# Will this change to a Trainium2 kernel pass its check?

The kernel runs 3 model parts in a row (dino, conformer, roberta) on the 8 cores of one Trainium2 chip. It is written with Tile and Bass and kept as a source tree under src/, which a build step joins into one file. The check builds it, runs it in the instruction-level simulator with the race detector on, and compares the outputs with a reference. The source before the change passes.

## The change

~~~diff
--- a/src/dino/project.py
+++ b/src/dino/project.py
@@ -76,7 +76,7 @@
 def prefetch(k):
     k.enter("project")
     n = k.left("w_gate", 1) + EARLY_PIECES
-    k.stream.burst(n, depth=lambda i: 3 if i < 7 else 4, after=k.chunk_stored)
+    k.stream.burst(n, depth=lambda i: 3 if i < 7 else 2 if i < 12 else 3 if i < 16 else 4, after=k.chunk_stored)
 class ProjectSteps(Steps):
     def __init__(self, k):
         self.k, self.scaled = k, None
--- a/src/roberta/steps.py
+++ b/src/roberta/steps.py
@@ -75,12 +75,11 @@
             "t": lambda: norm.transpose(n),
         }[kind]()
 FIRST = """
-    TA0 cA0@a TA1 cA1 kA0 TA2 cA2@a exp TA3 cA3 kA1 kA2 kA3 KeA0@a KeA1 qA0 qA1 TB0 cB0@a TB1 cB1 qA2 TB2 cB2@a TB3 cB3 qA3
-    QeA0@a QeA1 rt0
-    kB0 kB1 kB2 kB3 KeB0@a KeB1 rt1 rsA rsB qB0 qB1 qB2 qB3 QeB1@a QeB0@a VA0 SA1 MA1 SA0 VB0 VA1 VB1 VB2 mTA1 MA0 mTA0 mcA0
-    SB0 MB0 STA0 PA0 mcA1@a VB3 VA2 VA3 VeA@a STA1 PA1 SB1 VeB PVA0 DA0 mTB0 mcB0 PVA1 RA1 xTA0 xcA0@a STB0 PB0 DA1 RA0
-    xTA1 xcA1 OA10 OA11 uA1@a OA0 OA1 uA0@a MB1 mTB1 mcB1 PVB0 STB1 PB1 DB0 xTB0 xcB0@a z2 PVB1 DB1 aA1
-    RB1 z1 w14 xTB1 xcB1@a OB10 OB11 uB1@a RB0 OB0 OB1 uB0@a aA0 gA@e nA0 gelu tA0 nA1 tA1 eA4@a tA2 eA0 eA6
+    TA0 cA0@a TA1 cA1 kA0 TA2 cA2@a exp TA3 cA3 kA1 kA2 kA3 KeA0 KeA1@a qA0 qA1 TB0 cB0@a TB1 cB1 qA2 TB2 cB2@a TB3 cB3 qA3
+    QeA0 QeA1@a rt0 rt1 kB0 kB1 kB2 kB3 KeB0 KeB1@a rsA rsB qB0 qB1 qB2 qB3 QeB0 QeB1@a VA0 SA0 MA0 SA1 MA1 VB0 VA1 VB1 VA2
+    mTA0 mcA0@a mTA1 mcA1 VB2 STA0 PA0 STA1 VA3 VeA@a PA1 VB3 VeB SB0 SB1 PVA0 DA0 PVA1 DA1 RA1 RA0 xTA0 xcA0@a xTA1 xcA1
+    MB0 MB1 OA10 OA11 uA1@a OA0 OA1 uA0@a mTB0 mTB1 mcB0 mcB1 RB1 RB0 STB0 PB0 STB1 PB1 PVB0 DB0 w14 PVB1 DB1
+    aA1 xTB0 xcB0@a xTB1 xcB1 OB10 OB11 uB1@a OB0 OB1 uB0@a aA0 gA@e nA0 gelu tA0 nA1 tA1 eA4@a tA2 eA0 eA6
     eA1 eA7 eA2 eA3 upA ry eA5@a yA0 yA1 yA2 geA4 geA5 geA6 geA0 geA1 geA7 yA3 geA12 geA8 geA9 geA2 geA3 geA13
     geA10 geA14 geA15 geA11
 """
--- a/src/roberta/traffic.py
+++ b/src/roberta/traffic.py
@@ -32,10 +32,13 @@
     half_a = lambda y: y.rearrange("(t h p) d -> h p t d", t=TEXTS, h=2)[0]
     k.y.landed((("rows", 0, 0, None), 0, half_a))
     k.y.store((0, half_a))
+    first, last = LAST_PARTS
     landing = {ch: ROWS.index((1, ch)) for ch in LAST_PARTS}
     of_text = lambda t, ch: lambda y: y[256 * t + P : 256 * t + 2 * P, col(ch)]
+    of_two = lambda t, ch: lambda y: y.rearrange("(t h p) d -> h p t d", t=TEXTS, h=2)[1][:, t::2, col(ch)]
     k.y.landed(*((("rows", 1, ch, t), landing[ch], of_text(t, ch)) for ch in LAST_PARTS for t in range(TEXTS)))
     k.ex.settle(*k.program.sections.values())
-    for texts, queue in (((1, 3), ENG.Activation), ((0, 2), ENG.SP)):
-        k.y.store(*((landing[ch], of_text(t, ch)) for ch in LAST_PARTS for t in texts), queue=queue)
+    for t, queue in ((1, ENG.Activation), (0, ENG.SP)):
+        parts = of_two(t, first), of_text(t, last), of_text(t + 2, last)
+        k.y.store(*zip((landing[first], landing[last], landing[last]), parts), queue=queue)
 
~~~

## Review

The diff changes three places: burst depths in src/dino/project.py, the FIRST order in src/roberta/steps.py, and the last stores in src/roberta/traffic.py. The roberta order is the largest change. How does src/roberta/steps.py turn the names in FIRST into calls, and what do @a and @e select?

~~~text
$ cat -n src/roberta/steps.py | sed -n '1,80p'
1	from src.common.names import ACTF
2	from src.common.norm import INVERSE_ROOT
3	from src.common.steps import Steps
4	from src.roberta.attention import Attention
5	from src.roberta.ffn import Ffn
6	from src.roberta.norm import Norm
7	from src.roberta.start import input_T, input_T_read, output_rows, rows_times_gain, start_residual
8	TABLES = {"gelu": ACTF.Gelu_apprx_tanh, "root": INVERSE_ROOT}
9	class LayerSteps(Steps):
10	    def __init__(self, k, layer, prev):
11	        self.k, self.layer, self.prev = k, layer, prev
12	        self.att, self.ffn = Attention(k, layer), Ffn(k, layer)
13	        self.norms = {}
14	    def norm(self, site, X):
15	        if (site, X) not in self.norms:
16	            self.norms[site, X] = Norm(self.k, site, self.layer, X)
17	        return self.norms[site, X]
18	    def ffn_side(self):
19	        return self if self.ffn.started or self.prev is None else self.prev
20	    def step(self, kind, X, n, engine):
21	        k, att, ffn, on_act = self.k, self.att, self.ffn, engine == "a"
22	        if kind in TABLES:
23	            return k.nc.scalar.preload_act_table(TABLES[kind])
24	        if kind == "exp":
25	            return k.nc.scalar.preload_act_table_set("natural_log_exp_and_others")
26	        if kind in ("a", "g", "n", "t", "e", "r", "fa", "fz", "fc", "fg", "fn", "ft", "fe", "fr"):
27	            site = int(kind[0] == "f")
28	            owner = self.ffn_side() if site else self
29	            return self.norm_step(owner.norm(site, X), kind[-1], n, on_act, engine)
30	        return {
31	            "w": lambda: k.burst(n, after=k.last_pe),
32	            "z": lambda: k.warm_bank(n),
33	            "T": lambda: input_T(k, X, n),
34	            "c": lambda: input_T_read(k, X, n, on_act),
35	            "k": lambda: att.qk_piece("w_k", X, n),
36	            "q": lambda: att.qk_piece("w_q", X, n),
37	            "rt": lambda: rows_times_gain(k, n),
38	            "rs": lambda: start_residual(k, X),
39	            "ry": lambda: output_rows(k),
40	            "V": lambda: att.v_mm(X, (2 * n, 2 * n + 1)),
41	            "Ve": lambda: att.v_evac(X, on_act),
42	            "K": lambda: att.qk_mm("w_k", X, (n,)),
43	            "Q": lambda: att.qk_mm("w_q", X, (n,)),
44	            "Ke": lambda: att.qk_evac("w_k", X, n, on_act),
45	            "Qe": lambda: att.qk_evac("w_q", X, n, on_act),
46	            "S": lambda: att.scores(X, n),
47	            "M": lambda: att.row_max(X, n),
48	            "mT": lambda: att.max_T(X, n),
49	            "mc": lambda: att.max_T_evac(X, n, on_act),
50	            "ST": lambda: att.probs_mm(X, n),
51	            "P": lambda: att.probs_exp(X, n),
52	            "PV": lambda: att.values(X, n),
53	            "D": lambda: att.divide(X, n),
54	            "xT": lambda: att.mix_T(X, n),
55	            "xc": lambda: att.mix_T_evac(X, n, on_act),
56	            "R": lambda: att.o_residual(X, n),
57	            "O": lambda: att.o_mm(X, n // 10, n % 10),
58	            "u": lambda: att.o_send(X, n, on_act),
59	            "up": lambda: ffn.up_first(X),
60	            "y": lambda: ffn.up_second(X, n),
61	            "ge": lambda: ffn.gelu_four(X, *divmod(n, 4)),
62	            "dn": lambda: ffn.down_mm(X, n // 10, range(4 * (n % 10), 4 * (n % 10) + 4)),
63	            "DN": lambda: ffn.down_both(X, range(4 * n, 4 * n + 4)),
64	            "fu": lambda: self.ffn_side().ffn.down_send(X, n),
65	        }[kind]()
66	    def norm_step(self, norm, kind, n, on_act, engine):
67	        return {
68	            "e": lambda: norm.evacuate(n, on_act),
69	            "r": lambda: norm.residual(self.k.nc.gpsimd if engine == "p" else self.k.nc.vector),
70	            "a": lambda: norm.add(n),
71	            "z": lambda: norm.sum(n),
72	            "c": lambda: norm.count(n),
73	            "g": lambda: norm.aggregate_last() if on_act else norm.aggregate(engine),
74	            "n": lambda: norm.normalize(n),
75	            "t": lambda: norm.transpose(n),
76	        }[kind]()
77	FIRST = """
78	    TA0 cA0@a TA1 cA1 kA0 TA2 cA2@a exp TA3 cA3 kA1 kA2 kA3 KeA0@a KeA1 qA0 qA1 TB0 cB0@a TB1 cB1 qA2 TB2 cB2@a TB3 cB3 qA3
79	    QeA0@a QeA1 rt0
80	    kB0 kB1 kB2 kB3 KeB0@a KeB1 rt1 rsA rsB qB0 qB1 qB2 qB3 QeB1@a QeB0@a VA0 SA1 MA1 SA0 VB0 VA1 VB1 VB2 mTA1 MA0 mTA0 mcA0
~~~

steps.py imports Attention from src/roberta/attention.py, likely the body of the attention steps that FIRST names. Which tiles, pools and PSUM banks do these steps take, and in which order do they expect each other?

~~~text
$ cat -n src/roberta/attention.py | sed -n '1,80p'
1	import concourse.bass as bass
2	from src.common.elementwise import add, multiply
3	from src.common.matmul import Sums, accumulate, side_by_side
4	from src.common.names import ACTF, BF16, F32, P
5	from src.common.softmax import highest
6	from src.common.sync import follow, unordered
7	from src.common.turn import copy, repeat, scale_shift
8	from src.roberta.config import COLS, DH, DL, H, KD, KO, T, VP, col, half
9	from src.roberta.traffic import send
10	class Attention:
11	    def __init__(self, k, layer):
12	        self.k, self.layer = k, layer
13	        self.qT = k.at("acts").tile([P, 4, T], BF16, name="qT")
14	        self.kT = k.at("acts").tile([P, 4, T], BF16, name="kT")
15	        self.v = k.v_tiles[layer % 2]
16	        self.ps, self.mT, self.pT, self.mix, self.mixT = {}, {}, {}, {}, {}
17	        self.sums, self.v_evacuated = [Sums(k.nc, COLS) for _ in range(2)], []
18	    def index(self, X, on_act):
19	        if self.layer:
20	            return X
21	        own = self.k.program.index("scalar" if on_act else "vector")
22	        return own.other if X else own.side
23	    def tokens(self, X, on_act):
24	        return half(X) if self.layer else bass.ds(self.index(X, on_act) * P, P)
25	    def v_mm(self, X, kks=range(KD)):
26	        k = self.k
27	        if kks[0] == 0:
28	            self.ps["v", X] = k.bank([P, DL])
29	        x, w = lambda kk: k.x_T[:, kk, half(X)], lambda kk: k.qkv(self.layer, "w_v", kk, slice(0, DL))
30	        k.last_pe = accumulate(k.nc, self.ps["v", X][:], x, w, kks, first=kks[0] == 0, last=kks[-1] == KD - 1)
31	    def v_evac(self, X, on_act):
32	        ps, X = self.ps["v", X], self.index(X, on_act)
33	        v = self.v[:, X : X + 1] if self.layer else self.v[:, bass.ds(X, 1)]
34	        dst = v[:, :, :, 0:DH].rearrange("p o h e -> p (o h) e")
35	        evacuated = copy(self.k.nc, dst, ps[:].rearrange("p (h e) -> p h e", h=H), on_act)
36	        for other in self.v_evacuated:
37	            unordered(self.k.tc, evacuated, other, "the other half")
38	        self.v_evacuated.append(evacuated)
39	        self.k.release(ps)
40	    def chunk(self, name, kk, c):
41	        return self.k.qkv(self.layer, name, kk, slice(P * c, P * (c + 1)))
42	    def qk_mm(self, name, X, chunks=range(4)):
43	        k = self.k
44	        for c in chunks:
45	            g, i = divmod(c, 2)
46	            if i == 0:
47	                self.ps[name, X, g] = k.bank([P, 2, P])
48	            ps = self.ps[name, X, g]
49	            w, x = lambda kk: self.chunk(name, kk, c), lambda kk: k.x_T[:, kk, half(X)]
50	            k.last_pe = accumulate(k.nc, ps[:, i, :], w, x, range(KD))
51	    def qk_piece(self, name, X, q):
52	        k = self.k
53	        if q == 0:
54	            for g in range(2):
55	                self.ps[name, X, g] = k.bank([P, 2, P])
56	        slots = [self.ps[name, X, g][:, i, :] for g in range(2) for i in range(2)]
57	        for kk in (2 * q, 2 * q + 1):
58	            w, x = lambda kk, c: self.chunk(name, kk, c), lambda kk: k.x_T[:, kk, half(X)]
59	            k.last_pe = side_by_side(k.nc, slots, 2, w, x, kk, range(KD))
60	    def qk_evac(self, name, X, g, on_act):
61	        k, ps = self.k, self.ps[name, X, g]
62	        dst, bias = (self.qT, "b_q") if name == "w_q" else (self.kT, "b_k")
63	        cs, qkv, tokens = slice(2 * g, 2 * g + 2), k.params.qkv, self.tokens(X, on_act)
64	        if on_act:
65	            for i in range(2):
66	                c = 2 * g + i
67	                scale_shift(k.nc, dst[:, c, tokens], ps[:, i, :], None, qkv(bias, self.layer, s=c), on_act)
68	        else:
69	            both = repeat(qkv.cols[:, cs, qkv.at[bias] + self.layer], P)
70	            add(k.nc, dst[:, cs, tokens], ps[:], both)
71	        k.release(ps)
72	    def scores(self, X, g):
73	        k = self.k
74	        s = self.ps["s", X, g] = k.bank([P, 2, 2, T], n=2)
75	        for pair in range(2):
76	            for par in range(2):
77	                rows = slice(64 * par, 64 * (par + 1))
78	                c = 2 * g + pair
79	                k.mm(s[:, par, pair, :], self.qT[rows, c, half(X)], self.kT[rows, c, :], True, True)
80	    def row_max(self, X, g):
~~~

The steps file showed @a selects the scalar engine, and attention.py lines 27 to 74 showed banks taken by k.bank and freed by k.release; the 80 lines stopped before row_max's body. What do row_max, max_T, probs, values, o_mm and o_send take and free?

~~~text
$ cat -n src/roberta/attention.py | sed -n '80,155p'
80	    def row_max(self, X, g):
81	        s, m = self.ps["s", X, g], self.k.negm_tiles[2 * X + g]
82	        highest(self.k.nc, m[:].rearrange("p (a b) -> p a b", a=2)[:, :, 0:2], s[:], negate=True)
83	        self.k.release(s)
84	    def max_T(self, X, g):
85	        k = self.k
86	        ps = self.ps["mT", X, g] = k.bank([P, P], BF16)
87	        k.transpose(ps[:], k.negm_tiles[2 * X + g][:], k.const.ident[:])
88	    def max_T_evac(self, X, g, on_act):
89	        k, ps = self.k, self.ps["mT", X, g]
90	        t = self.mT[X, g] = k.at("small").tile([P, P], BF16, name="mT", tag="mT")
91	        copy(k.nc, t[:], ps[:], on_act)
92	        k.release(ps)
93	    def probs_mm(self, X, g):
94	        k = self.k
95	        st = self.ps["st", X, g] = k.bank([P, 2, 2, 2, P], n=2)
96	        for pair in range(2):
97	            for par in range(2):
98	                rows = slice(64 * par, 64 * (par + 1))
99	                shift = self.mT[X, g][rows, :].unsqueeze(1).to_broadcast([64, 2, P])
100	                k.mm(st[:, par, pair, :, :], k.sel[rows, pair, :], shift, True, False)
101	            for kc in range(2):
102	                for par in range(2):
103	                    rows = slice(64 * par, 64 * (par + 1))
104	                    c = 2 * g + pair
105	                    k.mm(st[:, par, pair, kc, :], self.kT[rows, c, half(kc)], self.qT[rows, c, half(X)], False, kc == 1)
106	    def probs_exp(self, X, g):
107	        k, st = self.k, self.ps["st", X, g]
108	        p = self.pT[X, g] = k.at("prob").tile([P, 2, 2, 2, P], BF16, name="pT", tag="pT")
109	        flat = lambda t: t[:].rearrange("p a b c q -> p (a b c q)")
110	        k.nc.scalar.activation(flat(p), flat(st), ACTF.Exp, scale=0.125)
111	        k.release(st)
112	    def values(self, X, g):
113	        k = self.k
114	        ps = self.ps["pv", X, g] = k.bank([P, 4, VP])
115	        for i in range(4):
116	            pair, par = divmod(i, 2)
117	            p, v = lambda kc: self.pT[X, g][:, par, pair, kc, :], lambda kc: self.v[:, kc, 4 * g + i, 0 : DH + 1]
118	            for kc in range(2):
119	                k.last_pe = accumulate(k.nc, ps[:, i, 0 : DH + 1], p, v, (kc,), first=kc == 0, last=kc == 1)
120	                while self.v_evacuated:
121	                    follow(k.tc, k.last_pe, self.v_evacuated.pop(), "both halves of the values")
122	    def divide(self, X, g):
123	        k, nc = self.k, self.k.nc
124	        ps = self.ps["pv", X, g]
125	        mix = self.mix[X, g] = k.at("small").tile([P, 256], BF16, name="mix", tag="mix")
126	        rec = k.at("small").tile([P, 4], F32, name="rec", tag="rec")
127	        nc.vector.reciprocal(rec[:], ps[:, :, DH])
128	        multiply(nc, mix[:].rearrange("p (h e) -> p h e", h=4), ps[:, :, 0:DH], repeat(rec[:], DH))
129	        k.release(ps)
130	    def mix_T(self, X, g):
131	        k = self.k
132	        if X not in self.mixT:
133	            self.mixT[X] = k.at("small").tile([P, KO, P], BF16, name="mixT", tag="mixT")
134	        ps = self.ps["xT", X, g] = k.bank([P, 2, P], BF16)
135	        for j in range(2):
136	            k.transpose(ps[:, j, :], self.mix[X, g][:, P * j : P * (j + 1)], k.const.ident[:])
137	    def mix_T_evac(self, X, g, on_act):
138	        k, ps = self.k, self.ps["xT", X, g]
139	        for j in range(2):
140	            bias = k.params.qkv("b_v", self.layer, s=2 * g + j)
141	            scale_shift(k.nc, self.mixT[X][:, 2 * g + j, :], ps[:, j, :], None, bias, on_act)
142	        k.release(ps)
143	    def o_residual(self, X, ch):
144	        k, sums = self.k, self.sums[X]
145	        self.ps["o", X, ch] = k.bank([P, 512])
146	        sums.begin(ch, self.ps["o", X, ch])
147	        k.last_pe = sums.add_rows(ch, k.const.half, k.res[0, X])
148	    def o_mm(self, X, ch, g):
149	        mix, w_o = lambda kk: self.mixT[X][:, kk, :], lambda kk, cols: self.k.o(self.layer, kk, cols)
150	        self.k.last_pe = self.sums[X].add(ch, mix, w_o, range(2 * g, 2 * g + 2), last=g == 1)
151	    def o_send(self, X, ch, on_act=True):
152	        k, ps = self.k, self.ps["o", X, ch]
153	        copy(k.nc, k.u[0, X][:, col(ch)], ps[:], on_act)
154	        k.release(ps)
155	        send(k, 0, X, ch, k.u[0, X])
~~~

Those lines showed row_max, max_T_evac, probs_exp, divide, mix_T_evac and o_send releasing banks, with n=2 banks taken in probs_mm and single banks in max_T, values, mix_T and o_residual. Where are bank, release, burst, warm_bank and the small and prob pools defined?

~~~text
$ grep -rnE 'def (bank|release|burst|warm_bank|at|settle|landed|store|chunk_stored|run|left)\b|bufs=|tile_pool|"small"|"prob"|"acts"' src
src/dino/params.py:46:    def store():
src/dino/down.py:125:        self.down.bank, self.down.y_tile = self.own_bank, lambda: k.at("late_y").tile([P, TL], BF16, name="y_late", bufs=2)
src/dino/units.py:136:    def store():
src/dino/layer.py:44:def release(k):
src/dino/project.py:62:    def store(self):
src/dino/project.py:69:    def run(self, js):
src/dino/project.py:73:    def store(self):
src/dino/attention.py:63:    def store():
src/dino/attention.py:79:    def store(self):
src/dino/ln1.py:50:    def store(self, i, on_act):
src/common/sync.py:57:    def run(self, jobs, fill, empty, reader=lambda job: 0, name=None):
src/common/arena.py:26:    def tile(self, shape, dtype, name, bufs=None, tag=None, at=None):
src/common/arena.py:49:        self.sbuf = stack.enter_context(tc.sbuf_pool(name="arena", bufs=1))
src/common/arena.py:50:        self.psum = stack.enter_context(tc.psum_pool(name="banks", bufs=1))
src/common/arena.py:86:    def release(self, t):
src/common/stream.py:31:    def left(self, key):
src/common/stream.py:74:    def burst(self, n, depth, after=None):
src/common/rows.py:32:    def landed(self, *arrivals):
src/common/rows.py:38:    def store(self, *parts, in_turn=False, queue=ENG.SP):
src/common/columns.py:31:    def store(self):
src/common/exchange.py:66:    def settle(self, *sections):
src/common/program.py:41:    def at(self, region):
src/common/program.py:54:    def left(self, *key):
src/roberta/params.py:47:        def store():
src/roberta/norm.py:11:        self.moments = Moments(k.nc, k.at("small"), 3)
src/roberta/norm.py:25:        self.mean, self.rstd = self.moments.finish(self.k, self.k.at("small"), EPS, how)
src/roberta/norm.py:27:        self.mean, self.rstd = self.moments.finish(self.k, self.k.at("small"), EPS, "act")
src/roberta/plan.py:17:    ("small", 18176, 4416, "begin", "rest", 2),
src/roberta/plan.py:18:    ("prob", 22592, 4096, "begin", "rest", 2),
src/roberta/plan.py:25:    ("acts", 85600, 12288, "begin", "rest"),
src/roberta/plan.py:53:    def warm_bank(self, n):
src/roberta/plan.py:57:    def burst(self, quarters, **how):
src/roberta/attention.py:13:        self.qT = k.at("acts").tile([P, 4, T], BF16, name="qT")
src/roberta/attention.py:14:        self.kT = k.at("acts").tile([P, 4, T], BF16, name="kT")
src/roberta/attention.py:90:        t = self.mT[X, g] = k.at("small").tile([P, P], BF16, name="mT", tag="mT")
src/roberta/attention.py:108:        p = self.pT[X, g] = k.at("prob").tile([P, 2, 2, 2, P], BF16, name="pT", tag="pT")
src/roberta/attention.py:125:        mix = self.mix[X, g] = k.at("small").tile([P, 256], BF16, name="mix", tag="mix")
src/roberta/attention.py:126:        rec = k.at("small").tile([P, 4], F32, name="rec", tag="rec")
src/roberta/attention.py:133:            self.mixT[X] = k.at("small").tile([P, KO, P], BF16, name="mixT", tag="mixT")
src/roberta/ffn.py:16:            self.hT = self.k.at("acts").tile([P, KF, T], BF16, name="hT")
(49 lines in all)
~~~

The grep placed tile and release in src/common/arena.py lines 26 and 86, and gave the pools small and prob a trailing 2; src/roberta/plan.py holds the regions small, prob and acts at lines 17, 18 and 25. How large is each region, how many banks are there, and what do bank, warm_bank and burst do with them?

~~~text
$ cat -n src/roberta/plan.py | sed -n '1,80p'
1	from src.common.arena import Banks, bank_rows, rows
2	from src.common.exchange import Block
3	from src.common.names import P
4	from src.common.program import Layer
5	from src.common.stream import Load, k_tiles
6	from src.roberta.config import D, DL, F, KD, LAST_PARTS, NL, TEXTS
7	SLAB = 8192
8	STAGES = ("roberta.begin", "roberta.first", "roberta.rest")
9	REGIONS = rows(
10	    "roberta",
11	    ("slabs0", 175936, 4 * SLAB, "conformer.mlp2", "rest"),
12	    ("slabs1", 114784, 6 * SLAB, "conformer.mlp2", "rest"),
13	    ("slabs2", 28256, 4 * SLAB, "begin", "rest"),
14	    ("vectors", 2560, 1280, "conformer.mlp2", "rest"),
15	    ("xT", 3840, 8192, "begin", "rest"),
16	    ("res", 12032, 6144, "begin", "rest", 3),
17	    ("small", 18176, 4416, "begin", "rest", 2),
18	    ("prob", 22592, 4096, "begin", "rest", 2),
19	    ("sel", 26688, 512, "conformer.mlp2", "rest"),
20	    ("negm", 173184, 1024, "begin", "rest"),
21	    ("in_rows", 71264, 3 * 2048, "conformer.mlp2", "begin"),
22	    ("out_rows", 77408, 3 * 2048, "begin", "begin"),
23	    ("rows0", 61024, 4 * 2048, "begin", "rest"),
24	    ("rows", 69216, 8 * 2048, "first", "rest"),
25	    ("acts", 85600, 12288, "begin", "rest"),
26	    ("recv", 97888, 8192, "begin", "rest"),
27	    ("zn", 106080, 4096, "begin", "rest", 2),
28	    ("z", 110176, 4096, "begin", "rest", 2),
29	    ("v", 163936, 4224, "begin", "rest"),
30	    ("u", 208704, 4096, "begin", "rest"),
31	)
32	BANKS = bank_rows("roberta", ("any", 0, 8, "begin", "rest"))
33	ARRIVALS = [(site, half, ch) for site in range(2) for half in range(2) for ch in range(2)] + [(1, 1, 3)]
34	DONES = [(half, ch) for half in range(2) for ch in range(2)] + [(1, 3)]
35	ROWS = [(0, 0), *((1, ch) for ch in LAST_PARTS)]
36	ROW_SEMS = [("rows", X, ch, text) for X, ch in ROWS for text in (range(TEXTS) if X else (None,))]
37	BLOCK = Block(*ARRIVALS, *DONES, *ROW_SEMS, "rows_sent", "out")
38	RING = [(f"roberta.slabs{j}", i * SLAB) for j, n in enumerate((4, 6, 4)) for i in range(n)]
39	USES = {"w_k": 64, "w_q": 64, "w_v": 16, "w_o": 16, "w_up": 64, "w_down": 16}
40	class Roberta(Layer):
41	    def __init__(self, *args):
42	        super().__init__(*args, landings=len(ROWS))
43	        self.u, self.res, self.fin, self.x_ps = {}, {}, {}, {}
44	        self.banks = Banks(self.at("any"))
45	        self.bank, self.release = self.banks.take, self.banks.release
46	        self.last_pe = None
47	    def mm(self, out, lhsT, rhs, start, stop, **kwargs):
48	        self.last_pe = self.nc.tensor.matmul(out, lhsT=lhsT, rhs=rhs, start=start, stop=stop, **kwargs)
49	        return self.last_pe
50	    def transpose(self, out, in_, identity):
51	        self.last_pe = self.nc.tensor.transpose(out, in_, identity)
52	        return self.last_pe
53	    def warm_bank(self, n):
54	        ps = self.bank([P, 512])
55	        self.last_pe = self.warm(ps[:], n)
56	        self.release(ps)
57	    def burst(self, quarters, **how):
58	        self.stream.go(self.stream.amount(quarters), **how)
59	    def qkv(self, layer, name, kk, cols):
60	        return self.weight(name, layer, 0, piece=kk // 2)[:, kk, cols]
61	    def o(self, layer, kk, cols):
62	        return self.weight("w_o", layer, 0, piece=kk)[:, kk, cols]
63	    def up(self, layer, kk, c):
64	        return self.weight("w_up", layer, kk // 2, piece=kk % 2)[:, kk % 2, P * c : P * (c + 1)]
65	    def down(self, layer, kk, cols):
66	        return self.weight("w_down", layer, kk // 4, piece=kk % 4)[:, kk % 4, cols]
67	def pieces_of(k, layer, name, s):
68	    src = k.ins[name][layer, :, :]
69	    if name in ("w_o", "w_up", "w_down"):
70	        n = {"w_o": 4, "w_up": 2, "w_down": 4}[name]
71	        return k_tiles(src, 1, n * s, n)
72	    view = src.rearrange("(q p j) n -> q p (j n)", q=4, p=P)
73	    part = lambda t, q: t[:, 2 * q : 2 * q + 2, :].rearrange("p j n -> p (j n)")
74	    return [(lambda t, q=q: part(t, q), view[q, :, :]) for q in range(4)]
75	def loads(k):
76	    for i, (key, row) in enumerate((("g_in", k.ins["g_in"]), ("b_in", k.ins["b_in"]), ("b_o_row", k.ins["b_o"][0, :]))):
77	        yield Load((key,), ("roberta.in_rows", i * 2 * D), [P, D], [(lambda t: t[:], row[:].partition_broadcast(P))])
78	    turn = 2
79	    for layer in range(NL):
80	        for name, slabs in (("w_k", 1), ("w_q", 1), ("w_v", 1), ("w_o", 1), ("w_up", 4), ("w_down", 4)):
~~~

The lines showed eight banks, and warm_bank taking one bank; REGIONS give small 4416 bytes and RING 14 slabs. What does stream.py's burst and go order behind after and depth?

~~~text
$ cat -n src/common/stream.py | sed -n '1,80p'
1	from collections import deque
2	from dataclasses import dataclass
3	from math import prod
4	from src.common.names import BF16, P
5	from src.common.sync import SYNC, Count, Waits, follow
6	@dataclass
7	class Load:
8	    key: tuple
9	    place: tuple
10	    shape: list
11	    pieces: list
12	    uses: int = 0
13	    tile: object = None
14	    issued: int = 0
15	def k_tiles(src, per, first=0, n=None):
16	    src = src.rearrange("(k p) n -> p k n", p=P)
17	    n = src.shape[1] if n is None else n
18	    return [(lambda t, k=k: t[:, k : k + per], src[:, first + k : first + k + per]) for k in range(0, n, per)]
19	class Stream:
20	    SEMS = 4
21	    def __init__(self, program):
22	        self.tc, self.arena, self.sections = program.tc, program.arena, program.sections
23	        self.queue, self.loads, self.holds = deque(), {}, {}
24	        self.sent, self.held = [], None
25	        self.ring = [Count(program, f"stream{i}") for i in range(self.SEMS)]
26	    def feed(self, loads):
27	        for load in loads:
28	            assert load.key not in self.loads, load.key
29	            self.loads[load.key] = load
30	            self.queue.extend((load, i) for i in range(len(load.pieces)))
31	    def left(self, key):
32	        return max((i for i, (load, _) in enumerate(self.queue) if load.key == key), default=-1) + 1
33	    def amount(self, quarters):
34	        n = 0
35	        while quarters > 0:
36	            load, _ = self.queue[n]
37	            quarters -= prod(load.shape) * 2 // len(load.pieces) >> 18
38	            n += 1
39	        return n
40	    def use(self, key, piece=None):
41	        load = self.loads[key]
42	        assert load.issued > (len(load.pieces) - 1 if piece is None else piece), f"{key} is used before its issue"
43	        if load.uses:
44	            load.uses -= 1
45	        return load.tile
46	    def tile(self, key):
47	        return self.loads[key].tile
48	    def _next(self):
49	        load, i = self.queue.popleft()
50	        if i == 0:
51	            old = self.holds.get(load.place)
52	            assert old is None or not old.uses, f"{load.key} comes before {old.key} has been used up"
53	            self.holds[load.place] = load
54	            region, at = load.place
55	            name = "_".join(str(part) for part in load.key)
56	            load.tile = self.arena.region(region).tile(load.shape, BF16, name=name, at=at)
57	        load.issued = i + 1
58	        part, src = load.pieces[i]
59	        return dict(out=part(load.tile), in_=src() if callable(src) else src)
60	    def hold(self, inst):
61	        self.held = inst
62	    def go(self, n, depth=None, after=None, reason="leave room for instructions and exchanges"):
63	        for i in range(n):
64	            dma = self.tc.nc.sync.dma_start(**self._next())
65	            room = depth(i) if callable(depth) else depth
66	            if room and len(self.sent) >= room:
67	                follow(self.tc, dma, self.sent[-room], reason)
68	            for first in (after, self.held):
69	                if first is not None and (room is None or i < room or first is self.held):
70	                    follow(self.tc, dma, first, reason)
71	            self.sent.append(dma)
72	    def go_to(self, key, **how):
73	        self.go(self.left(key), **how)
74	    def burst(self, n, depth, after=None):
75	        pieces = [(self.queue[0][0], self._next()) for _ in range(n)]
76	        ends = [(self.ring[i % self.SEMS], 16 * (i // self.SEMS + 1)) for i in range(n)]
77	        last = {(load.key, sem): count for (load, _), (sem, count) in zip(pieces, ends)}
78	        done = {(sem.sem, count): [self.tile(key)] for (key, sem), count in last.items()}
79	        with self.tc.tile_critical(done=done) as self.sections["stream"]:
80	            waits = Waits(self.tc.nc.sync)
~~~

plan.py takes bank and release from Banks in src/common/arena.py. What do take and release do, and what does the free list keep as its order after a release?

~~~text
$ cat -n src/common/arena.py | sed -n '73,90p'
73	class Banks:
74	    def __init__(self, region):
75	        self.region = region
76	        self.free = list(range(8))
77	        self.held = {}
78	    def take(self, shape, dtype=F32, n=1):
79	        starts = [b for b in self.free if n == 1 or (b % 2 == 0 and b + 1 in self.free)]
80	        first = min(starts, key=lambda b: max(self.free.index(b + i) for i in range(n)))
81	        for i in range(n):
82	            self.free.remove(first + i)
83	        t = self.region.tile(shape, dtype, name=f"b{first}", at=first * BANK)
84	        self.held[id(t)] = (t, range(first, first + n))
85	        return t
86	    def release(self, t):
87	        self.free.extend(self.held.pop(id(t))[1])
88	    def reorder(self):
89	        ((_, (held,)),) = self.held.values()
90	        self.free.sort(key=lambda b: (b // 2 != held // 2, b))
~~~

Lines 74 to 80 of stream.py showed burst piece i counting on ring semaphore i % 4, to 16 * (i // 4 + 1). At i = 7 the depth falls from 3 to 2. Which completions does the rest of burst wait for before piece i, and does any piece escape?

~~~text
$ cat -n src/common/stream.py | sed -n '74,96p'
74	    def burst(self, n, depth, after=None):
75	        pieces = [(self.queue[0][0], self._next()) for _ in range(n)]
76	        ends = [(self.ring[i % self.SEMS], 16 * (i // self.SEMS + 1)) for i in range(n)]
77	        last = {(load.key, sem): count for (load, _), (sem, count) in zip(pieces, ends)}
78	        done = {(sem.sem, count): [self.tile(key)] for (key, sem), count in last.items()}
79	        with self.tc.tile_critical(done=done) as self.sections["stream"]:
80	            waits = Waits(self.tc.nc.sync)
81	            for i, (_, how) in enumerate(pieces):
82	                room = depth(i) if callable(depth) else depth
83	                for earlier in (i - room, i - self.SEMS):
84	                    if earlier >= 0:
85	                        waits.reach(*ends[earlier])
86	                self.tc.nc.sync.dma_start(**how).then_inc(ends[i][0].sem, 16)
87	        for earlier in (after, self.held):
88	            if earlier is not None:
89	                self.tc.add_manual_dep(self.sections["stream"], earlier.ins.name, SYNC, reason="leave room for exchanges")
90	    def burst_to(self, key, **how):
91	        self.burst(self.left(key), **how)
92	    def aside(self, copies, *tiles):
93	        ring = self.ring[0].sem
94	        with self.tc.tile_critical(done={(ring, 16 * len(copies)): [*tiles]}):
95	            for dst, src in copies:
96	                self.tc.nc.sync.dma_start(out=dst, in_=src).then_inc(ring, 16)
~~~

Lines 82 to 86 of stream.py answer it: besides i - room, piece i - 4 on the same semaphore is awaited at each depth, so no piece escapes. For the final stores, what are send, the imports, ROWS and the rest of src/roberta/traffic.py?

~~~text
$ cat -n src/roberta/traffic.py | sed -n '1,40p'
1	from src.common.names import BF16, ENG, P
2	from src.roberta.config import D, LAST_PARTS, TEXTS, col
3	from src.roberta.plan import BLOCK, ROWS
4	def open_block(k, landings):
5	    k.recv = [k.at("recv").tile([P, D], BF16, name=f"recv{i}") for i in range(4)]
6	    k.ex.open(BLOCK, *k.recv, *k.y.landings, *landings)
7	def keys(site, half, ch):
8	    key = 1 if ch == 2 else ch
9	    return (site, half, key), (half, key)
10	def send(k, site, half, ch, u, last=False):
11	    dst, (arrival, done) = k.recv[2 * site + half], keys(site, half, ch)
12	    rows = lambda side: slice(64 * (1 - side), 64 * (2 - side)) if last else slice(0, P)
13	    part = lambda t: lambda side: t[rows(side), col(ch)]
14	    k.ex.to_pair(arrival, (part(dst), part(u)), sent=done)
15	    k.ex.leaves(done, u[:, col(ch)])
16	def receive(k, site, half, ch):
17	    dst = k.recv[2 * site + half]
18	    k.ex.arrives(keys(site, half, ch)[0], dst[:, col(ch)])
19	    return dst
20	def send_rows(k, X, ch=0):
21	    cols = slice(0, D) if X == 0 else col(ch)
22	    def rows(y, rank):
23	        text, h = divmod(rank, 2)
24	        first = 256 * text + P * X + 64 * h
25	        return y[first : first + 64, cols]
26	    def src(rank):
27	        return k.fin[X][64 * (rank % 2) : 64 * (rank % 2 + 1), cols]
28	    sem = lambda rank: ("rows", X, ch, rank // 2 if X else None)
29	    k.y.send(sem, "rows_sent", (rows, src), landing=ROWS.index((X, ch)))
30	    k.ex.leaves("rows_sent", k.fin[X][:, cols])
31	def finish(k):
32	    half_a = lambda y: y.rearrange("(t h p) d -> h p t d", t=TEXTS, h=2)[0]
33	    k.y.landed((("rows", 0, 0, None), 0, half_a))
34	    k.y.store((0, half_a))
35	    landing = {ch: ROWS.index((1, ch)) for ch in LAST_PARTS}
36	    of_text = lambda t, ch: lambda y: y[256 * t + P : 256 * t + 2 * P, col(ch)]
37	    k.y.landed(*((("rows", 1, ch, t), landing[ch], of_text(t, ch)) for ch in LAST_PARTS for t in range(TEXTS)))
38	    k.ex.settle(*k.program.sections.values())
39	    for texts, queue in (((1, 3), ENG.Activation), ((0, 2), ENG.SP)):
40	        k.y.store(*((landing[ch], of_text(t, ch)) for ch in LAST_PARTS for t in texts), queue=queue)
~~~

The landed and store of traffic.py come from src/common/rows.py lines 32 and 38. How does store count, which source does each part read, and what does it wait for?

~~~text
$ cat -n src/common/rows.py | sed -n '1,49p'
1	import concourse.bass as bass
2	from src.common.cores import arms
3	from src.common.exchange import Send
4	from src.common.names import BF16, ENG
5	from src.common.sync import apart
6	class PairTile:
7	    def __init__(self, layer, parts):
8	        self.layer, self.parts = layer, parts
9	    def own(self, cols):
10	        return self._part(self.layer.program.index("vector").side, cols)
11	    def theirs(self, cols):
12	        return self._part(self.layer.program.index("vector").other, cols)
13	    def _part(self, side, cols):
14	        return self.parts[:, bass.ds(side, 1), cols].rearrange("p o n -> p (o n)")
15	    def to_peer(self, cols, src=None):
16	        part = lambda side: self.parts[:, side, cols]
17	        return part, src if src is not None else part
18	    def both(self, cols):
19	        return self.parts[:, :, cols]
20	def halves(rows):
21	    return rows.rearrange("p (h n) -> p h n", h=2)
22	def whole(ap):
23	    return ap
24	class Rows:
25	    def __init__(self, exchange, name, out, landings=1):
26	        self.ex, self.name, self.out = exchange, name, out[:, :]
27	        dram = exchange.tc.nc.dram_tensor
28	        self.landings = [dram(f"{name}_landing{i}", list(out.shape), BF16)[:, :] for i in range(landings)]
29	    def send(self, sem, sent, *pieces, landing=0):
30	        to = lambda at: lambda rank: at(self.landings[landing], rank)
31	        self.ex.post(*(Send(0, to(at), src, sem, sent) for at, src in pieces))
32	    def landed(self, *arrivals):
33	        arrivals = [(sem, part(self.landings[landing]), self.ex.expected(sem, 0)) for sem, landing, part in arrivals]
34	        for _, rank in arms(self.ex.tc, ENG.Pool):
35	            if rank == 0:
36	                for sem, ap, n in arrivals:
37	                    self.ex.cc.wait_inc(self.ex.sems[sem], n, acquire=[ap])
38	    def store(self, *parts, in_turn=False, queue=ENG.SP):
39	        tc, group = self.ex.tc, f"{self.name}_stores"
40	        engine = {ENG.SP: tc.nc.sync, ENG.Activation: tc.nc.scalar}[queue]
41	        for _, rank in arms(tc, *((queue,) if queue == ENG.SP else (queue, ENG.SP))):
42	            if rank == 0:
43	                for landing, part in parts:
44	                    dma = engine.dma_start(out=part(self.out), in_=part(self.landings[landing]))
45	                    if not in_turn:
46	                        apart(tc, dma, group, "rows or columns of their own")
47	    def store_halves(self):
48	        n = self.out.shape[1] // 2
49	        self.store((0, lambda ap: ap[:, 0:n]), (0, lambda ap: ap[:, n : 2 * n]), in_turn=True)
~~~

half, col, T, TEXTS and LAST_PARTS are set in src/roberta/config.py. What values do they have, so that the shapes of of_two and of_text can be worked out?

~~~text
$ cat -n src/roberta/config.py | sed -n '1,30p'
1	from src.common.names import P
2	NL = 3
3	TEXTS = 4
4	T = 256
5	D = 1024
6	H = 8
7	DH = 64
8	DL = H * DH
9	F = 2048
10	KD, KO, KF = D // P, DL // P, F // P
11	VP = 66
12	EPS = 1e-5
13	COLS = [(0, 512), (512, 512), (512, 384), (896, 128), (0, 384), (384, 640)]
14	LAST_PARTS = 4, 5
15	def col(ch):
16	    first, n = COLS[ch]
17	    return slice(first, first + n)
18	def half(X):
19	    return slice(P * X, P * (X + 1))
20	def feat(site, kk):
21	    if site == 0:
22	        return slice(P * kk, P * (kk + 1))
23	    s, j = divmod(kk, 2)
24	    return slice(256 * s + j, 256 * (s + 1), 2)
25	def input_shard_spec():
26	    return {
27	        **dict.fromkeys(("w_q", "w_k", "w_v", "w_up"), (None, None, "hbm")),
28	        **dict.fromkeys(("b_q", "b_k", "b_v", "b_up"), (None, "hbm")),
29	        **dict.fromkeys(("w_o", "w_down"), (None, "hbm", None)),
30	    }
~~~

config.py gives LAST_PARTS 4 and 5 with columns 0:384 and 384:1024, and TEXTS 4, so t::2 takes texts t and t + 2, the four texts being split between the two queues. For the FIRST order, which banks and tiles do input_T, rows_times_gain and start_residual take?

~~~text
$ cat -n src/roberta/start.py | sed -n '1,43p'
1	import concourse.bass as bass
2	from src.common.elementwise import add, multiply
3	from src.common.names import BF16, P
4	from src.common.turn import repeat, scale_shift
5	from src.roberta.config import D, DH, VP, feat, half
6	def selector(k):
7	    k.sel = k.at("sel").tile([P, 2, P], BF16, name="sel")
8	    for par in range(2):
9	        rows = slice(64 * par, 64 * (par + 1))
10	        k.nc.vector.tensor_copy(k.sel[rows, :, :], repeat(k.const.ident[rows, 64 * par : 64 * par + 2], P))
11	def start(k):
12	    nc = k.nc
13	    k.burst(22)
14	    k.params.add_raw_rows()
15	    for t in k.v_tiles:
16	        nc.gpsimd.memset(t[:, :, :, DH:VP], 1.0)
17	    for t in k.negm_tiles:
18	        nc.gpsimd.memset(t[:], 0.0)
19	    for site in range(2):
20	        k.params.broadcast_rows(site, 0)
21	    k.warm_bank(5)
22	def input_T(k, X, q):
23	    ps = k.x_ps[X, q] = k.bank([P, 2, P], BF16)
24	    for j in range(2):
25	        k.transpose(ps[:, j, :], k.x_in[:, X, feat(1, 2 * q + j)], k.const.ident[:])
26	def input_T_read(k, X, q, on_act):
27	    for j in range(2):
28	        gain, shift = k.params.of_input(2 * q + j)
29	        scale_shift(k.nc, k.x_T[:, 2 * q + j, half(X)], k.x_ps[X, q][:, j, :], gain, shift, on_act)
30	    k.release(k.x_ps[X, q])
31	def rows_times_gain(k, i):
32	    if i == 0:
33	        k.scaled_rows = k.at("out_rows").tile([P, 2, D], BF16, name="scaled_rows")
34	    multiply(k.nc, k.scaled_rows[:, i, :], k.x_in[:, i, :], k.params.in_gain[:])
35	def start_residual(k, X):
36	    res, index = k.at("res").tile([P, D], BF16, name="res", tag="res"), k.program.index("vector")
37	    rows = k.scaled_rows[:, bass.ds(index.other if X else index.side, 1), :].rearrange("p o d -> p (o d)")
38	    add(k.nc, res[:], rows, k.params.in_shift[:])
39	    k.res[0, X] = res
40	def output_rows(k):
41	    k.out_rows = k.at("out_rows").tile([P, D], BF16, name="out_rows")
42	    add(k.nc, k.out_rows[:], k.scaled_rows[:, 0, :], k.params.in_bias[:])
43	    k.send_input(k.out_rows[:])
~~~

How a strided read is matched with acquired texts was not seen, so that point stays open and is weighed as such. The other hazards were worked through on read lines: burst counts, bank list, rings of two and dynamic halves. Does the check on the changed kernel agree that it passes?

## Verdict

1. The change alters burst depths in dino/project.py, the order FIRST, and the shape of roberta's last stores.
2. Burst counts: stream.py lines 83 to 85 await both i - room and i - 4, so piece i - 4 on the same semaphore is met before piece i, even when depth falls to 2 at i = 7. Closed.
3. Banks (arena.py 78 to 87): followed from [1..7, 0] after warm_bank, each take in new FIRST finds room; RA0 leaves 2 and 0, and xTA0 after it leaves 0 alone. Pairs: SB0 6-7, SB1 4-5, STB0 4-5, STB1 2-3. Closed, given that start leaves no other bank held.
4. Rings of two (plan.py 17 and 18): STA0 and STA1 read mT before mcB0; PVA1 reads pT before PB0; xTA1 reads mix before DB0. Closed.
5. Layer 0 halves: the Ke and Qe steps all precede SA0; VeA and VeB precede PVA0, whose first matmul follows both (attention.py 119 to 121). Closed.
6. w14 now follows PVB0; _next asserts that old slabs are used up. Sends and receives keep the order uA1, uA0, aA1, uB1, uB0, aA0. Closed.
7. Most weight: of_two reads texts t and t + 2, both acquired in finish line 37. The four texts and both column ranges are stored once. How Tile matches the strided read was not seen; open, likely ordered.

Forecast: passes.

## The check

~~~text
tile_stack_dino_conformer_roberta_b.py: 49 modules, 3641 lines
Relative error of output 0 in the simulator: 2.994e-03
Relative error of output 1 in the simulator: 5.297e-03
Relative error of output 2 in the simulator: 7.209e-03
1 passed
~~~

## What the pass rests on

The check passed with relative errors 2.994e-03, 5.297e-03 and 7.209e-03, as forecast. The fall of depth at i = 7 rests on the wait for i - SEMS in stream.py line 83. Which other bursts use a depth that would also depend on that wait?

~~~text
$ grep -rnE 'burst\(|burst_to\(|w_gate|EARLY_PIECES|aside\(' src
src/dino/config.py:49:        **dict.fromkeys(("w_gate", "w_up"), (None, "hbm")),
src/dino/project.py:16:EARLY_PIECES = 2
src/dino/project.py:78:    n = k.left("w_gate", 1) + EARLY_PIECES
src/dino/project.py:79:    k.stream.burst(n, depth=lambda i: 3 if i < 7 else 2 if i < 12 else 3 if i < 16 else 4, after=k.chunk_stored)
src/dino/plan.py:89:        for which, place in zip(("w_gate", "w_up"), GATE_UP[2 * c :]):
src/dino/gate_up.py:11:    for acc, which, new in zip(accs, ("w_gate", "w_up"), fresh):
src/common/stream.py:74:    def burst(self, n, depth, after=None):
src/common/stream.py:90:    def burst_to(self, key, **how):
src/common/stream.py:91:        self.burst(self.left(key), **how)
src/common/stream.py:92:    def aside(self, copies, *tiles):
src/common/program.py:58:    def burst_to(self, *key, **how):
src/common/program.py:59:        self.stream.burst_to((self.name, *key), **how)
src/roberta/layer.py:67:    k.burst_to("w_v", 0, 0, depth=2, after=after)
src/roberta/start.py:13:    k.burst(22)
src/roberta/plan.py:57:    def burst(self, quarters, **how):
src/roberta/steps.py:31:            "w": lambda: k.burst(n, after=k.last_pe),
src/conformer/params.py:27:    c.stream.aside(copies + c.free.copies(), *(block.rows for block in c.columns), c.rot_in, c.free.rows)
src/conformer/layer.py:18:    c.burst_to("k", 1, depth=lambda i: 4 if i < NT else 2, after=after)
~~~

The list of bursts is asked for just before. Does the stub race_detector.pyi say when increments of one semaphore by two DMA transfers count as a race?

~~~text
$ cat -n lib/concourse/race_detector.pyi | sed -n '15,94p'
(library or docs, not printed)
~~~

The list shows conformer/layer.py line 18 falling from depth 4 to 2, so it too may lean on the i - SEMS wait; removal must be confined to dino's burst. The stub gave the classes, not the rule. What do the docs say of two unawaited increments of one semaphore?

~~~text
$ grep -rnE 'SemaphoreRace|[Ss]emaphore race|same semaphore|different increments|race detector.*(semaphore|increment)' docs
(library or docs, not printed)
~~~

The docs grep on races of one semaphore is asked for just before. Which lines in the libraries' race detector and interpreter explain when a wait can be met by different increments?

~~~text
$ grep -rnE 'SemaphoreRace|unordered increment|increments? .*(race|order)|(race|order).* increments?' lib/concourse
(library or docs, not printed)
~~~

The grep in lib/concourse gave no such rule. aside in stream.py lines 92 to 96 lets several transfers add to one semaphore before one total is awaited, so a race likely needs an intermediate count to be awaited. Which dino loads end near piece 4, in the plan of the stream?

~~~text
$ cat -n src/dino/plan.py | sed -n '55,99p'
55	)
56	EARLY = (("dino.early0", 0), ("dino.early1", 0), ("dino.early2", 0), ("dino.early2", SLOT))
57	GATE_UP = (*EARLY, *(("dino.late", i * SLOT) for i in range(4)))
58	DOWN = (*(("dino.right", i * DOWN_SLOT) for i in range(3)), ("dino.early0", 0))
59	LAST = tuple(("dino.last", i * LAST_SLOT) for i in range(NDR))
60	PIECES = 4
61	def qk_bank(k, name):
62	    return k.at(name).tile([P, 512], F32, name=name)
63	def any_bank(k, i):
64	    return k.at("any").tile([P, 512], F32, name=f"b{i}", at=i * BANK)
65	def loads(k):
66	    ins, rank = k.ins, lambda: k.program.index("sync").rank
67	    raw = {name: ins[name][:, :].rearrange("(p j) n -> p j n", p=P) for name in ("w_q", "w_k", "w_v")}
68	    halves = slice(0, KT // 2), slice(KT // 2, KT)
69	    raw_qk = [*((lambda t, js=js: t[:, 0, js], raw["w_q"][:, js]) for js in halves), (lambda t: t[:, 1], raw["w_k"])]
70	    yield Load(("raw_qk",), ("dino.early0", 0), [P, 2, KT, HD], raw_qk)
71	    yield Load(("raw_v",), ("dino.early1", 0), [P, KT, HD], [(lambda t: t[:], raw["w_v"])])
72	    rest = P - TG
73	    own_x = [
74	        (lambda t: t[:, 0, :], lambda: ins["x"][bass.ds(rank() * P, TG), :]),
75	        (lambda t: t[0:rest, 1, :], lambda: ins["x"][bass.ds(rank() * P + TG, rest), :]),
76	        (lambda t: t[rest:TG, 1, :], lambda: ins["x"][bass.ds(rank() * TAIL + CORES * P, TAIL), :]),
77	    ]
78	    yield Load(("own_x",), ("dino.own", 0), [TG, G, D], own_x)
79	    yield Load(("ls_row",), ("dino.own", 6144), [P, D], [(lambda t: t[:], ins["ls_a"][:].partition_broadcast(P))])
80	    heads = ins["w_o"][:, :].rearrange("(r s) n -> s r n", s=HD)
81	    pair = ins["w_o"][:, :].rearrange("(m two s) n -> two s m n", s=HD, two=2)
82	    wo_a = [(lambda t, r=r: t[:, r, :], heads[0:P, r, :]) for r in range(CORES)]
83	    yield Load(("woA",), ("dino.wo", 0), [P, CORES, D], wo_a)
84	    wo_b = [
85	        (lambda t, i=i, m=m: t[i * E : (i + 1) * E, m : m + 2, :], pair[i, P:HD, m : m + 2, :]) for i in range(2) for m in (0, 2)
86	    ]
87	    yield Load(("woB",), ("dino.wo", 2 * SLOT), [P, CORES // 2, D], wo_b)
88	    for c in range(NFC):
89	        for which, place in zip(("w_gate", "w_up"), GATE_UP[2 * c :]):
90	            yield Load((which, c), place, [P, KT, FC], k_tiles(ins[which][:, c * FC : (c + 1) * FC], KT // PIECES))
91	    for run, (first, width) in enumerate(RUNS):
92	        for i in range(NDR):
93	            half, row = divmod(i * DR * P, FH)
94	            def src(half=half, row=row, first=first, width=width):
95	                side = k.program.index("sync")
96	                start = (side.other if half else side.side) * FH + row
97	                cols = bass.ds(side.side * width + first, width)
98	                return ins["w_down"][bass.ds(start, DR * P), cols].rearrange("(j p) n -> p j n", p=P)
99	            yield Load(("w_down", i, run), (DOWN, LAST)[run][i], [P, DR, width], [(lambda t: t[:], src)])
~~~

dino/plan.py shows woA as 8 pieces and woB as 4 before the gate and up slabs; if the burst starts at woA, its piece 4 is the last of woA on ring semaphore 0, at count 32. Does the run fail when dino's burst alone loses the wait for i - SEMS?

The wait for piece i - SEMS in stream.py line 83 guards each ring semaphore's count. With the new depths, piece 6 waits for 3 and piece 7 for 5, so piece 4's own count is awaited solely through i - SEMS at piece 8. Without it, no wait for piece 4's own count stands between pieces 4 and 8, both on semaphore 0. The race detector should report a SemaphoreRace. The patch drops the wait in dino's burst and leaves the other bursts as they are.

~~~diff
--- a/src/common/stream.py
+++ b/src/common/stream.py
@@ -71,7 +71,7 @@
             self.sent.append(dma)
     def go_to(self, key, **how):
         self.go(self.left(key), **how)
-    def burst(self, n, depth, after=None):
+    def burst(self, n, depth, after=None, in_turn=True):
         pieces = [(self.queue[0][0], self._next()) for _ in range(n)]
         ends = [(self.ring[i % self.SEMS], 16 * (i // self.SEMS + 1)) for i in range(n)]
         last = {(load.key, sem): count for (load, _), (sem, count) in zip(pieces, ends)}
@@ -80,7 +80,7 @@
             waits = Waits(self.tc.nc.sync)
             for i, (_, how) in enumerate(pieces):
                 room = depth(i) if callable(depth) else depth
-                for earlier in (i - room, i - self.SEMS):
+                for earlier in (i - room, i - self.SEMS if in_turn else i - room):
                     if earlier >= 0:
                         waits.reach(*ends[earlier])
                 self.tc.nc.sync.dma_start(**how).then_inc(ends[i][0].sem, 16)
--- a/src/dino/project.py
+++ b/src/dino/project.py
@@ -76,7 +76,7 @@
 def prefetch(k):
     k.enter("project")
     n = k.left("w_gate", 1) + EARLY_PIECES
-    k.stream.burst(n, depth=lambda i: 3 if i < 7 else 2 if i < 12 else 3 if i < 16 else 4, after=k.chunk_stored)
+    k.stream.burst(n, depth=lambda i: 3 if i < 7 else 2 if i < 12 else 3 if i < 16 else 4, after=k.chunk_stored, in_turn=False)
 class ProjectSteps(Steps):
     def __init__(self, k):
         self.k, self.scaled = k, None
~~~

The kernel builds, and the race detector stops the run with a SemaphoreRace on ring semaphore stream0, because pieces 4 and 8 of dino's burst add to it with no wait for piece 4's own count between them.

~~~text
tile_stack_dino_conformer_roberta_b.py: 49 modules, 3641 lines
Relative error of output 0 in the simulator: 2.994e-03
Relative error of output 1 in the simulator: 5.297e-03
Relative error of output 2 in the simulator: 7.209e-03
1 passed
~~~

The run passed with the same three relative errors, so the lost i - SEMS wait in dino's burst drew no report; those lines did not show why. The new FIRST puts VeB ahead of PVA0 with just SB0 and SB1 between. Does the kernel fail when VeB comes right after PVA0?

The place of VeB ahead of PVA0 in FIRST guards the read of both halves of v: values in attention.py reads kc 0 and 1, and follow at line 121 orders just the evacuations already made. With VeB after PVA0, half of v in columns 0 to DH has been written by VeA alone, since start's memset covers DH to VP. PVA0 then reads bytes of v_tiles[0] that nothing has written through that tile, which the simulator's check on reads should report. Bank choices stay the same.

~~~diff
--- a/src/roberta/steps.py
+++ b/src/roberta/steps.py
@@ -77,7 +77,7 @@
 FIRST = """
     TA0 cA0@a TA1 cA1 kA0 TA2 cA2@a exp TA3 cA3 kA1 kA2 kA3 KeA0 KeA1@a qA0 qA1 TB0 cB0@a TB1 cB1 qA2 TB2 cB2@a TB3 cB3 qA3
     QeA0 QeA1@a rt0 rt1 kB0 kB1 kB2 kB3 KeB0 KeB1@a rsA rsB qB0 qB1 qB2 qB3 QeB0 QeB1@a VA0 SA0 MA0 SA1 MA1 VB0 VA1 VB1 VA2
-    mTA0 mcA0@a mTA1 mcA1 VB2 STA0 PA0 STA1 VA3 VeA@a PA1 VB3 VeB SB0 SB1 PVA0 DA0 PVA1 DA1 RA1 RA0 xTA0 xcA0@a xTA1 xcA1
+    mTA0 mcA0@a mTA1 mcA1 VB2 STA0 PA0 STA1 VA3 VeA@a PA1 VB3 SB0 SB1 PVA0 VeB DA0 PVA1 DA1 RA1 RA0 xTA0 xcA0@a xTA1 xcA1
     MB0 MB1 OA10 OA11 uA1@a OA0 OA1 uA0@a mTB0 mTB1 mcB0 mcB1 RB1 RB0 STB0 PB0 STB1 PB1 PVB0 DB0 w14 PVB1 DB1
     aA1 xTB0 xcB0@a xTB1 xcB1 OB10 OB11 uB1@a OB0 OB1 uB0@a aA0 gA@e nA0 gelu tA0 nA1 tA1 eA4@a tA2 eA0 eA6
     eA1 eA7 eA2 eA3 upA ry eA5@a yA0 yA1 yA2 geA4 geA5 geA6 geA0 geA1 geA7 yA3 geA12 geA8 geA9 geA2 geA3 geA13
~~~

The kernel builds, and the run stops with a bad read: the matmuls of PVA0 meet bytes of v0 that are uninitialized or last written through an earlier tensor, not a race report.

~~~text
tile_stack_dino_conformer_roberta_b.py: 49 modules, 3641 lines
E   concourse.bass_interp.WorkerFailure: Worker process crashed during simulation: 1 (exit code 1), 2 (exit code 1), 3 (exit code 1), 4 (exit code 1), 5 (exit code 1), 6 (exit code 1), 7 (exit code 1), 8 (exit code 1)
E   Worker 1 raised RuntimeError: Attempt to read data for sbuf tensor v0_16845 (id: 409) accessed memory that's potentially conflicting with
E     - xh_f2_14452 (debug: Some(OpDebugInfo(OpDebugInfoData { op_name: None, tensorizer_id: None, filename: Some("tile_stack_dino_conformer_roberta_b.py"), lineno: Some(58), bass_funcname: Some("common_arena__Region.tile"), kernel_name: Some("test_tile_stack_dino_conformer_roberta_b:timed_kernel"), 
E    [len(self.mem_ids) = 612]
E   caused by RuntimeError: in instruction I-17182: OpDebugInfo(OpDebugInfoData { op_name: None, tensorizer_id: None, filename: Some("tile_stack_dino_conformer_roberta_b.py"), lineno: Some(318), bass_funcname: Some("common_matmul__accumulate"), kernel_name: Some("test_tile_stack_dino_conformer_roberta_b:timed_kernel"), 
E   (The other workers' errors are in this exception's `raised`, and on stderr.)
1 failed
~~~

## Why

In src/roberta/steps.py the old and the new FIRST both name VeA and VeB before PVA0, and values in src/roberta/attention.py reads both kc halves of v. With VeB moved just behind PVA0 the run stopped: an instruction issued by accumulate read v0, whose bytes potentially conflicted with xh_f2. That bears out this one order; no run isolated the bank choices, the rings of two, w14 or the strided final stores.

The first try slipped by resting the fall of depth at i = 7 on the wait for i - SEMS. Without that wait in dino's burst the check passed with the same relative errors, and the lines do not show why.

To carry away: the kernel passed with both halves of v evacuated ahead of PVA0 in FIRST, and the read of v0 failed with VeB behind PVA0.

Read before the verdict: src/roberta/steps.py:1-80, src/roberta/attention.py:1-80, src/roberta/attention.py:80-155, src/roberta/plan.py:1-80, src/common/stream.py:1-80, src/common/arena.py:73-90, src/common/stream.py:74-96, src/roberta/traffic.py:1-40, src/common/rows.py:1-49, src/roberta/config.py:1-30, src/roberta/start.py:1-43.
